# Will this change to a Trainium2 kernel pass its check?

The kernel runs 4 model parts in a row (falcon, t5enc, olmo, t5dec) on the 8 cores of one Trainium2 chip. It is written with Tile and Bass and kept as a source tree under src/, which a build step joins into one file. The check builds it, runs it in the instruction-level simulator with the race detector on, and compares the outputs with a reference. The source before the change passes.

## The change

~~~diff
--- a/src/common/handover.py
+++ b/src/common/handover.py
@@ -1,5 +1,4 @@
 from src.common.arena import BANKS, in_bytes
-from src.common.base import BF16, P
 from src.common.plan import PASSED
 class Rows:
     def __init__(self, tiles, per, width):
@@ -17,13 +16,6 @@
             mine = layer.mine(sync, out.shape[2])
             src = tile_.rearrange("p (g n) -> p g n", g=per)[:, :, mine]
             layer.stream.plain(out[:, per * n : per * n + per, :], src)
-    def keep(self, layer):
-        self.dram = layer.nc.dram_tensor(layer.name + "_x", [P * len(self), self.width], BF16)
-        for i in range(len(self)):
-            layer.stream.plain(self.dram[i * P : (i + 1) * P, :], self[i])
-    def own_rows(self, layer, out, n):
-        rows = self.dram.rearrange("(i r) d -> r i d", i=len(self))[layer.mine(layer.nc.sync, n), :, :]
-        layer.stream.plain(out, rows.rearrange("t i (b c) -> (t b) i c", b=P // n))
 class Step:
     def __init__(self, name, act, mbytes=0.0):
         self.name, self.act, self.mbytes = name, act, mbytes
--- a/src/olmo/attention.py
+++ b/src/olmo/attention.py
@@ -1,7 +1,7 @@
 from src.common.base import ALU, BF16, F32, P, cut_in, flat
 from src.common.exchange import BY_RANK, ROWS
 from src.common.norms import rsqrt_on_act, square_sum, sum_over_cores
-from src.common.psum import accumulate, add_turned, affine, turned
+from src.common.psum import accumulate, affine, turned
 from src.common.softmax import add_mask, exponents as exp_rows, row_max as max_rows
 from src.olmo.config import CW, D, E, EPS, H, KT, SM_SCALE
 def rope_tables(s, i, nm, g):
@@ -15,16 +15,8 @@
     v.tensor_tensor(out=sh[:, :, 0, :], in0=gh[:, :, 0, :], in1=sn, op=ALU.mult)
     minus = s.nsn[:, i, :].unsqueeze(1).to_broadcast([P, 2, 64])
     v.tensor_tensor(out=sh[:, :, 1, :], in0=gh[:, :, 1, :], in1=minus, op=ALU.mult)
-def channels(k):
-    h, j = divmod(k, 8)
-    return slice(1024 * h + j, 1024 * (h + 1), 8)
-def transpose_x(s, i, banks):
-    for q in range(4):
-        ps = s.bank(banks[q % len(banks)], [P, 4, P], F32, "xt")
-        add_turned(s.nc, ps, [s.x[i][:, channels(4 * q + j)] for j in range(4)], s.const.ident[:], True, True)
-        affine(s.nc, "act" if q % 2 else "dve", s.xT[:, 4 * q : 4 * q + 4, i * P : (i + 1) * P], ps[:])
 def project(s, ps, m, i, ks=range(KT)):
-    pairs = [(s.xT[:, k, i * P : (i + 1) * P], s.w[m][k]) for k in ks]
+    pairs = [(s.x[i][:, k, :], s.w[m][k]) for k in ks]
     accumulate(s.nc, ps[:], pairs, start=ks[0] == 0, stop=ks[-1] == KT - 1)
 def sum_squares(s, ps, i, j):
     square_sum(s.nc, s.tile("junk", [P, CW])[:], ps[:], s.stat[:, 2 * i + j : 2 * i + j + 1])
@@ -46,7 +38,7 @@
     nc.tensor.transpose(ps[:], s.stat[:], s.const.identf[:])
     row = s.sbuf("statT", [4, P], F32)
     affine(nc, "act", row[:], ps[:])
-    s.ex.gather(name, s.ssq_all[:], row[:], **ROWS)
+    s.ex.broadcast(name, s.ssq_all[:], row[:], **ROWS)
 def qk_scales(s, bank):
     ps = s.bank(bank, [P, 4], F32, "tot")
     first = sum_over_cores(s.nc, ps[:], s.ssq_all[:], s.sel4[:])
--- a/src/olmo/kernel.py
+++ b/src/olmo/kernel.py
@@ -4,9 +4,9 @@
 from src.common.psum import affine
 from src.olmo.attention import (
     exponents, heads_T, mix_heads, normalize, open_scores, probs_T, project, qk_scales, rope_tables, rotate, row_max,
-    scale_keys, scale_queries, scores, send_statistics, sum_squares, transpose_x,
+    scale_keys, scale_queries, scores, send_statistics, sum_squares,
 )
-from src.olmo.config import CW, KT, NT, T, TOK
+from src.olmo.config import CW, KT, NT, T
 from src.olmo.ffn import down, down_late_last, finish_hidden, gate_up, gate_up_open
 from src.olmo.final import (
     fold, norm_and_add, rows_for_all, rows_for_rank0, square_rows, store_rows_for_all, sum_partials,
@@ -17,28 +17,26 @@
     DEPTH, State, down_loads, early_steps, gate_up_loads, landings, load_pool_library, load_wo, make_late_constants,
     tiles,
 )
-from src.t5enc.plan import spare_landings
+from src.t5enc.plan import own_rows as own_rows_before, spare_landings
 def make(program, before):
     s = State(program)
     take(s, before, "o")
     return s, early_steps(s, before)
 def queries_keys_values(s, before, tail):
     take_over(s, before, "g", (EARLY_HEAP, *HEAPS))
-    tiles(s, before.rows, spare_landings(before))
+    tiles(s, before.turned, spare_landings(before))
     s.ex.open(sets(tail.sets), landings(s, tail.landings))
+    for i in range(NT):
+        s.ex.broadcast("own", s.xown[:, i, :], own_rows_before(before, i), group="own", rearrange="R (S t) c -> S (t R) c")
+    s.ex.arrive("own")
     load_pool_library(s)
     s.nc.scalar.preload_act_table_set("natural_log_exp_and_others")
     affine(s.nc, "act", s.nsn[:], s.sn, -1.0)
-    transpose_x(s, 0, (4, 5, 6, 7))
     q = [s.bank(0, [P, CW], F32, "q0")]
-    s.keep_warm(2, 2)
-    project(s, q[0], "w_q", 0, range(0, 8))
-    transpose_x(s, 1, (4, 5, 6, 7))
+    project(s, q[0], "w_q", 0)
     v = s.vps = [s.bank(4 + i, [P, CW], F32, f"v{i}") for i in range(NT)]
     load_wo(s)
     s.stream.load(gate_up_loads(s, 2), depth=DEPTH)
-    s.x.keep(s)
-    project(s, q[0], "w_q", 0, range(8, KT))
     sum_squares(s, q[0], 0, 0)
     for i in range(NT):
         rope_tables(s, i, "q", s.gq)
@@ -59,10 +57,13 @@
     s.stream.load(gate_up_loads(s, 3), depth=DEPTH)
     tail("W2")
     project(s, v[0], "w_v", 0, range(0, 4))
+    s.ex.settle("own")
     send_statistics(s, 6, "ssq")
     project(s, v[0], "w_v", 0, range(4, KT))
     s.nc.scalar.copy(s.v[0][:], v[0][:])
-    tail("D3 T3", *lent(s, 7, 6))
+    tail("D3", *lent(s, 7, 6))
+    s.ex.arrive("ssq", hold=True)
+    tail("T3")
 def lent(s, *banks):
     return [s.bank(n, [P, 512], name="tail") for n in banks]
 def attention(s):
@@ -133,7 +134,6 @@
     s.stream.load(gate_up_loads(s, 4) + down_loads(s, (0, 1, 3)), after=s.sent, depth=DEPTH)
     take(s, before, "d")
     early[0].act(None)
-    s.x.own_rows(s, s.sbuf("xown", [P, NT, CW])[:], TOK)
     gate_up(s, first, range(0, 6), slice(P, T))
     gate_up_open(s, second)
     gate_up(s, second, range(0, 6))
--- a/src/olmo/oproj.py
+++ b/src/olmo/oproj.py
@@ -22,8 +22,8 @@
 def x_part(s, i, qs, banks):
     for q, b in zip(qs, banks):
         ps = s.x2ps[i, q] = s.bank(b, [P, 4, P], F32, "x2")
-        blocks = [s.x[i][:, r * CW + h : (r + 1) * CW : 2] for r in (2 * q, 2 * q + 1) for h in range(2)]
-        add_turned(s.nc, ps, blocks, s.const.ident[:], True, False)
+        x = s.x[i][:, 4 * q : 4 * q + 4, :]
+        s.nc.tensor.matmul(ps[:], s.const.ident[:], x, start=True, stop=False, skip_group_check=True)
 def y_norm(s, i):
     v = s.nc.vector
     ya = s.y_all[i]
--- a/src/olmo/plan.py
+++ b/src/olmo/plan.py
@@ -18,14 +18,15 @@
         40, y_all0=4160, y_all1=4160, part_all0=4096, y_own0=544, y_own1=544,
         ssq_all=512, part_all1_0=1024, part_all1_1=1024,
     ),
-    **in_a_row(163, xT=8192, wo=8192, qT=1024, kT=1024, v0=512, v1=512),
+    **in_a_row(171, wo=8192, qT=1024, kT=1024, v0=512, v1=512),
+    "xown": 182,
     **in_a_row(72, qr0=1024, qr1=1024, kr0=1024, kr1=1024),
 })
 EARLY_HEAP, HEAPS, LATE_HEAP = (76, 84), ((188, 192), (193.25, 194)), (24, 28)
 GU_STEPS = ("g0 u0 g1 u1", "g2 u2", "g3 u3", "g4", "u4 g5 u5 g6 u6")
 sets = lambda more: Block(
-    ["ssq", "mix0", "mix1", "y0", "y1", "part0", "part1", "part13", "rows0", *more],
-    groups=["parts", "y", "rows"],
+    ["own", "ssq", "mix0", "mix1", "y0", "y1", "part0", "part1", "part13", "rows0", *more],
+    groups=["own", "parts", "y", "rows"],
     like=dict(y0="ssq", part0="mix0", part1="mix1", rows0="ssq"),
 )
 
--- a/src/olmo/tiles.py
+++ b/src/olmo/tiles.py
@@ -32,6 +32,7 @@
     ones_where(g, fold[:, 8:], [[-1, P]], 0, 8, range(0, P * N_CORES, P))
 def tiles(s, x, mixed):
     s.x = x
+    s.sbuf("xown", [P, NT, CW])
     s.sbuf("ssq_all", [4 * N_CORES, P], F32)
     s.mix_all = [view.rearrange("p r (h t) -> p r h t", h=H) for view in mixed]
     s.y_all = s.several("y_all", NT, [P, N_CORES, YW], F32)
@@ -40,7 +41,6 @@
     s.part_all1 = s.several("part_all1_", 4, [P, 512])
     s.rows_all, s.out_all = (flat(t[:]).bitcast(BF16)[:, 0:D] for t in s.y_all)
     s.out_all = cut_in(s.out_all, N_CORES)
-    s.sbuf("xT", [P, KT, T])
     s.sbuf("stat", [P, 4], F32)
     s.sbuf("rsc", [P, 4], F32)
     s.sbuf("qT", [P, H, T])
@@ -53,7 +53,7 @@
         out=s.rsc[:, 0:1], in0=s.const.minus_half[:, 0:1], scalar1=1.0, scalar2=None, op0=ALU.mult
     )
 def landings(s, more):
-    shared = [s.ssq_all, *s.y_all, *s.y_own, s.part_all0, *s.part_all1]
+    shared = [s.xown, s.ssq_all, *s.y_all, *s.y_own, s.part_all0, *s.part_all1]
     return [t[:] for t in shared] + more
 def early_steps(s, before):
     s.w, s.wgu, s.wgu_tile, s.wd = {}, {}, {}, {}
@@ -77,11 +77,11 @@
     return loads
 def attention_weights(s, m):
     n = ("w_q", "w_k", "w_v").index(m)
-    src = s.ins[m].rearrange("(h p k) n -> h p k n", p=P, k=8)
+    src = s.ins[m].rearrange("(h r p j) n -> h p r (j n)", h=2, p=P, j=2)
     loads, s.w[m] = [], {}
     for h in range(2):
         t = s.over(f"{m}{h}", [P, 8, CW], kib=8 * n + 4 * h)
-        loads.append(Load(t[:], src[h]))
+        loads.append(Load(t[:].rearrange("p (r j) n -> p r (j n)", j=2), src[h], [t[:]]))
         s.w[m] |= {8 * h + k: t[:, k, :] for k in range(8)}
     return loads
 def load_wo(s):
--- a/src/t5enc/ffn.py
+++ b/src/t5enc/ffn.py
@@ -1,11 +1,11 @@
-from src.common.base import ACTF, ALU, P, cut_in, flat
+from src.common.base import ACTF, ALU, BF16, P, cut_in, flat
 from src.common.exchange import BY_RANK
-from src.common.psum import accumulate, add_turned, affine, product, times_row
+from src.common.psum import accumulate, add_turned, affine, product, times_row, turned
 from src.common.routes import rows_to_rank0, store_on_rank0
 from src.common.sections import gated_tiles
 from src.common.stream import cut
-from src.t5enc.config import DC, NF, NT, N_NEXT
-from src.t5enc.plan import out_view, part_view, ssq_group, xy_view
+from src.t5enc.config import DC, NF, NT
+from src.t5enc.plan import out_view, own_rows, part_view, ssq_group, xy_view
 from src.t5enc.wo import ffn_columns
 def ffn_up(e, i, j):
     nc, bank = e.nc, e.next_bank()
@@ -66,13 +66,13 @@
     add(half[:, 0:2, :], half[:, 0:2, :], half[:, 2:4, :])
     add(half[:, 0, :], half[:, 0, :], half[:, 1, :])
     add(own_rows(e, i), half[:, 0, :], e.res[i][:])
-def own_rows(e, i):
-    return e.outp[i % 2][:] if i < N_NEXT else out_view(e, i)[:, 0, :]
 def send_out(e, i):
-    if i < N_NEXT:
-        e.ex.gather(("out", i), out_view(e, i), own_rows(e, i), **BY_RANK)
-    else:
-        rows_to_rank0(e.ex, ("out", i), own_rows(e, i), lambda r: out_view(e, i)[:, r, :])
+    rows_to_rank0(e.ex, ("out", i), own_rows(e, i), lambda r: out_view(e, i)[:, r, :])
+def send_turned(e, i):
+    view = cut_in(e.next_bank()[:].bitcast(BF16)[:, 0 : 2 * P], 2)
+    blocks = [own_rows(e, i)[:, j:DC:2] for j in range(2)]
+    turned(e.nc, view, blocks, e.const.ident[:], cut_in(e.xtp[i][:], 2), "act")
+    e.ex.gather(("xt", i), xy_view(e, i), e.xtp[i][:], **BY_RANK)
 def store_out(e, i):
     store_on_rank0(e, cut(e.out[i * P : (i + 1) * P, :], flat(out_view(e, i)), 1024))
 
--- a/src/t5enc/kernel.py
+++ b/src/t5enc/kernel.py
@@ -6,10 +6,10 @@
 from src.common.sections import Relay
 from src.t5enc.attention import attend, mix, normalize, scores, softmax, transpose_p
 from src.t5enc.config import KT_D, NF, NT
-from src.t5enc.ffn import combine, down, ffn_unit, ffn_up, send_out, send_partials, store_out
+from src.t5enc.ffn import combine, down, ffn_unit, ffn_up, send_out, send_partials, send_turned, store_out
 from src.t5enc.plan import (
     ATTENTION, FEED_FORWARD, FREE_BANK, HAND_OVER, HAND_OVER_BANKS, O_BANK, PT_BANKS, SCORE_BANKS, SETS, START,
-    START_BANKS, TAIL_SETS, in_blocks, landings,
+    START_BANKS, TAIL_SETS, landings, tail_landings,
 )
 from src.t5enc.project import first_k, project_qk, project_v, row_broadcast, row_stats, scale_qk, transpose_x
 from src.t5enc.tiles import (
@@ -55,7 +55,7 @@
 class Tail:
     sets = TAIL_SETS
     def __init__(self, e):
-        self.e, self.steps, self.landings = e, feed_forward_steps(e), in_blocks(e)
+        self.e, self.steps, self.landings = e, feed_forward_steps(e), tail_landings(e)
     def __call__(self, script, *banks):
         self.e.use_banks(banks)
         run_script(script, self.steps)
@@ -130,6 +130,7 @@
         "T": lambda i: send_partials(e, i),
         "C": lambda i: combine(e, i),
         "R": lambda i: send_out(e, i),
+        "B": lambda i: send_turned(e, i),
         "W": lambda i: store_out(e, i),
     }
 
--- a/src/t5enc/plan.py
+++ b/src/t5enc/plan.py
@@ -13,7 +13,7 @@
     block=100, block2=120, block3=132, scratch=139, w_u=163, bias=183, v=201.875,
     **in_a_row(
         183, gu0=512, gu1=512, gu2=512, gl0=256, gl1=256, gl2=256, rb2_0=512, rb2_1=512,
-        outp0=512, outp1=512, sst0=512, sst1=512, res0=512, res1=512,
+        xtp0=512, xtp1=512, sst0=512, sst1=512, res0=512, res1=512,
     ),
 ))
 BLOCK, BLOCK2, BLOCK3, SCRATCH = 20 * 1024, 12 * 1024, 7 * 1024, 24 * 1024
@@ -45,9 +45,11 @@
 START_BANKS = (5, 6, 7, 0, 1, 2, 3, 4)
 PT_BANKS, O_BANK, FREE_BANK, SCORE_BANKS = (0, 1), 2, 3, (4, 6)
 HAND_OVER_BANKS = (4, 5, 6, 7, 3)
-KINDS = dict(mix=NT, xy=NT, part=3, out=2, ssq=len(SSQ_GROUPS))
+KINDS = dict(mix=NT, xy=NT, part=3, out=2, xt=N_NEXT, ssq=len(SSQ_GROUPS))
 SETS = Block([(kind, i) for kind, n in KINDS.items() for i in range(n)])
 TAIL_SETS = [(kind, i) for kind in ("part", "out") for i in range(KINDS[kind], NT)]
+def tail_landings(e):
+    return [e.block("part", 0), e.block2("part", 2), e.xyraw[:, 0, 0:16]]
 def landings(e):
     return in_blocks(e) + [t[:] for t in (e.mix01, *e.xy, *e.ssq)]
 def in_blocks(e):
@@ -63,7 +65,9 @@
 def xy_view(e, i):
     return cut_in(e.xy[i][:], 8)
 def out_view(e, i):
-    return xy_view(e, i) if i < N_NEXT else part_view(e, i - 2)
+    return (e.block("part", 0), e.block2("part", 2))[i] if i < N_NEXT else part_view(e, i - 2)
+def own_rows(e, i):
+    return out_view(e, i)[:, 0, :]
 def ssq_group(i):
     return next(n for n, group in enumerate(SSQ_GROUPS) if i in group)
 def ssq_view(e, i):
@@ -82,6 +86,6 @@
     A8 M3 A9 N4 P10 P11 X1 M4 A10 A11 F0 N5 O2 O3 M5
 """
 FEED_FORWARD = """
-    F1 X2 F2 F3 X3 O4 O5 X4 F4 X5 G1 Z0 Z1 Z2 Z5 D0 T0 G2 C0 R0 Z3 D1 T1 G3 C1 R1 Z6 W0 D2 T2 G4 W1 Z7 Z4 G5
+    F1 X2 F2 F3 X3 O4 O5 X4 F4 X5 G1 Z0 Z1 Z2 Z5 D0 T0 G2 C0 R0 Z3 D1 T1 B0 G3 C1 R1 Z6 W0 D2 T2 B1 G4 W1 Z7 Z4 G5
 """
 
--- a/src/t5enc/tiles.py
+++ b/src/t5enc/tiles.py
@@ -1,7 +1,7 @@
 from concourse import bass
 from src.common.arena import Region, Turns, in_bytes
-from src.common.base import F32, P
-from src.common.handover import Rows, load_step
+from src.common.base import F32, P, cut_in
+from src.common.handover import load_step
 from src.common.layer import Layer
 from src.common.norms import in_runs
 from src.common.softmax import exponents
@@ -52,11 +52,11 @@
     e.nmax, e.rinv = t("nmax", [P, 2 * 2 * NT], F32), t("rinv", [P, NT, HEADS], F32)
 def landing_tiles(e):
     e.xy = e.several("xy", NT, [P, 16 * P])
-    e.rows = Rows([t[:] for t in e.xy[:N_NEXT]], 1, D)
+    e.turned = [cut_in(t[:], KT_D) for t in e.xy[:N_NEXT]]
     e.ssq = [e.tile(f"ssq_in{n}", [P, 8 * 32 * len(group)]) for n, group in enumerate(SSQ_GROUPS)]
 def ffn_tiles(e):
     e.gu, e.gl, e.rb2 = e.several("gu", 3, [P, 2 * P]), e.several("gl", 3, [P, P]), e.several("rb2_", 2, [P, P], F32)
-    e.hid, e.outp = e.several("hid", NT, [P, NF * P]), e.several("outp", 2, [P, DC])
+    e.hid, e.xtp = e.several("hid", NT, [P, NF * P]), e.several("xtp", N_NEXT, [P, 2 * P])
     e.sst = e.several("sst", 2, [P, 8 * 32])
 def constants(e):
     nc = e.nc
~~~

## Review

The change moves the transposition of x from the olmo layer into the t5enc feed-forward and adds a broadcast named own. The broadcast of own, its arrive and settle, and the new arrive of ssq rest on src/common/exchange.py. How do gather, broadcast, arrive and hold count and wait?

~~~text
$ cat -n src/common/exchange.py | sed -n '1,80p'
1	from contextlib import ExitStack
2	from concourse import bass
3	from src.common.base import CORES, ENG, WHOLE_CHIP
4	from src.common.ordering import follow, note_own_send, skip_own_sends, skip_triggers
5	from src.common.routes import address, arms
6	BY_RANK = dict(repeat="R p f -> S p R f")
7	ROWS = dict(repeat="R p f -> S (R p) f")
8	SPREAD = dict(repeat="R (i j) f -> S (R i) (j f)", sizes={"i": 16, "j": 8})
9	class Block:
10	    def __init__(self, sets, groups=(), like=()):
11	        self.sets, self.groups, self.like = list(sets), list(groups), dict(like)
12	        assert len(set(self.sets)) == len(self.sets) and set(self.like) <= set(self.sets)
13	        self.slots = len(self.sets) - len(self.like) + len(self.groups)
14	class Set:
15	    def __init__(self, slot):
16	        self.slot, self.triggers = slot, []
17	        self.forget()
18	    def expect(self, count, into, ranks=range(CORES)):
19	        for rank in ranks:
20	            self.owed[rank] += count
21	            self.into[rank].append(into)
22	    def forget(self):
23	        self.owed, self.into = dict.fromkeys(range(CORES), 0), {r: [] for r in range(CORES)}
24	class Group:
25	    def __init__(self, slot):
26	        self.slot, self.due, self.sources = slot, dict.fromkeys(range(CORES), 0), {r: [] for r in range(CORES)}
27	    def note(self, rank, source, count):
28	        self.due[rank] += count
29	        self.sources[rank].append(source)
30	class Exchange:
31	    def __init__(self, tc):
32	        self.tc, self.nc, self.cc, self._open = tc, tc.nc, None, None
33	    def open(self, block, landings):
34	        assert self._open is None, "the block before is still open"
35	        self._open, landings = ExitStack(), list(landings)
36	        self.cc = self._open.enter_context(
37	            self.tc.collective(replica_groups=WHOLE_CHIP, sems=block.slots, shared_outs=landings)
38	        )
39	        free, self._sets = iter(self.cc.sems), {}
40	        for name in block.sets:
41	            shared = name in block.like
42	            self._sets[name] = Set(self._sets[block.like[name]].slot if shared else next(free))
43	        self._groups = {name: Group(next(free)) for name in block.groups}
44	    def close(self):
45	        for name in self._groups:
46	            self.settle(name)
47	        owing = [name for name, one in self._sets.items() if any(one.owed.values())]
48	        assert not owing, f"nobody awaits {owing}"
49	        self._open.close()
50	        self._open = None
51	    def broadcast(self, name, dst, src, *, group=None, **pattern):
52	        one, group = self._sets[name], group and self._groups[group]
53	        one.expect(self.cc.remote_dma_broadcast_einops(
54	            dst, src, remote_sem=one.slot, local_sem=group.slot if group else None, **pattern
55	        ), dst)
56	        one.triggers.append(self.cc.last_trigger.ins)
57	        note_own_send(self.tc, self.cc.last_trigger.ins)
58	        if group:
59	            for rank in range(CORES):
60	                group.note(rank, src, self.nc.gpsimd.remote_dma_broadcast_local_sem_inc)
61	    def arrive(self, name, into=None, hold=False):
62	        one = self._sets[name]
63	        owed, landed = set(one.owed.values()), one.into[0]
64	        assert len(owed) == 1, f"{name} brings the cores different counts: {one.owed}"
65	        one.forget()
66	        return self.cc.wait_inc(one.slot, *owed, acquire=landed if into is None else into, block_collective=hold)
67	    def arrive_on(self, rank, *names):
68	        for one in (self._sets[name] for name in names):
69	            self.cc.wait_inc(one.slot, one.owed[rank], acquire=one.into[rank])
70	    def forget(self, *names):
71	        for name in names:
72	            self._sets[name].forget()
73	    def gather(self, name, dst, src, **how):
74	        self.broadcast(name, dst, src, **how)
75	        return self.arrive(name)
76	    def skip_own(self, name, inst):
77	        skip_triggers(self.tc, inst.ins, self._sets[name].triggers)
78	    def send(self, name, moves, *, group=None, then=None, apart=False, behind=()):
79	        group, plans = group and self._groups[group], {rank: moves(rank) for rank in range(CORES)}
80	        set_of = lambda rank: self._sets[name(rank) if callable(name) else name]
~~~

Exchange.gather calls broadcast and then arrive, with hold left at False, and arrive passes hold to wait_inc as block_collective. The file goes on past the first 80 lines. How does the remainder carry groups?

~~~text
$ cat -n src/common/exchange.py | sed -n '81,119p'
81	        for rank, plan in plans.items():
82	            lanes = [engine for engines, _, _ in plan for engine in engines]
83	            assert len(set(lanes)) == len(lanes), (rank, lanes)
84	            for engines, src, to in plan:
85	                for dst_rank, landing in to:
86	                    set_of(rank).expect(len(engines), landing, [dst_rank])
87	                if group:
88	                    group.note(rank, src, len(engines))
89	        for arm, rank in arms(self.tc, [ENG.Pool]):
90	            sem, fused = set_of(rank).slot.sem, []
91	            for engines, src, to in plans[rank]:
92	                found = [(landing, *address(arm, dst_rank, engines)) for dst_rank, landing in to]
93	                into = [bass.Dst(landing, rid=rid, pnc=pnc, write_sem=sem) for landing, rid, pnc, _ in found]
94	                fused.append(bass.RemoteDMATransfer(dma_engine_mask=found[0][3], srcs=[src], dsts=into))
95	            if fused:
96	                sent = self.cc.remote_dma_fused(fused, local_sem=group.slot if group else None)
97	                if apart:
98	                    skip_own_sends(self.tc, sent.ins, "it shares no bytes with the broadcasts before it")
99	                for one in behind:
100	                    follow(self.tc, sent.ins, one.ins, "leave the DMA engines to the loads")
101	            if then:
102	                then(rank)
103	    def settle(self, name):
104	        group = self._groups[name]
105	        due, group.due = group.due, dict.fromkeys(range(CORES), 0)
106	        if not any(due.values()):
107	            return
108	        sources, group.sources = group.sources, {r: [] for r in range(CORES)}
109	        def wait(count, aps):
110	            return self.cc.wait_inc(group.slot, count, acquire_for_writing=aps, block_collective=True)
111	        if len(set(due.values())) == 1:
112	            every = []
113	            for ap in (ap for r in range(CORES) for ap in sources[r]):
114	                if not any(ap is one for one in every):
115	                    every.append(ap)
116	            return wait(due[0], every)
117	        for _, rank in arms(self.tc, [ENG.Pool]):
118	            if due[rank]:
119	                wait(due[rank], sources[rank])
~~~

Broadcast with a group counts a local semaphore that settle awaits. Where do the tiles of the encoder lie, which blocks do they overlap, and what are the offsets of outp, xy, block and block2?

~~~text
$ cat -n src/t5enc/plan.py | sed -n '1,80p'
1	from src.common.arena import in_a_row, places, slots
2	from src.common.base import BF16, F32, P, cut_in
3	from src.common.exchange import Block
4	from src.t5enc.config import DC, KT_D, NT, N_NEXT, N_PB, N_PT, N_SN, SSQ_GROUPS, T
5	EARLY_HEAP, HEAP = (31, 32), (194, 201.875)
6	PLACES = places(dict(
7	    w_k=0, w_q=8, w_v=16, qt=28,
8	    w_d0=0, w_d1=16,
9	    xy=32,
10	    w_o=56, w_g=64, kt=84, xres=87, **in_a_row(90, mixq0=512, mixq1=512, mixt0=512, mixt1=512),
11	    mix01=92, hid=92,
12	    **in_a_row(92, res2=512, res3=512, res4=512, res5=512),
13	    block=100, block2=120, block3=132, scratch=139, w_u=163, bias=183, v=201.875,
14	    **in_a_row(
15	        183, gu0=512, gu1=512, gu2=512, gl0=256, gl1=256, gl2=256, rb2_0=512, rb2_1=512,
16	        outp0=512, outp1=512, sst0=512, sst1=512, res0=512, res1=512,
17	    ),
18	))
19	BLOCK, BLOCK2, BLOCK3, SCRATCH = 20 * 1024, 12 * 1024, 7 * 1024, 24 * 1024
20	IN_BLOCK = dict(
21	    mix=(slots(0, NT - 2, 4096), [8, 2 * P], BF16),
22	    xt=((0,), [KT_D // 2, T], BF16),
23	    pout=(slots(0, 2, 4096), [8, DC], BF16),
24	    half=((8192,), [4, DC], F32),
25	    part=((12288, 16384), [8, DC], BF16),
26	    rb=((12288,), [T], F32),
27	    xs=((16384,), [NT, DC], BF16),
28	)
29	IN_BLOCK2 = dict(
30	    xt=((0,), [KT_D // 2, T], BF16),
31	    part=(slots(0, 3, 4096), [8, DC], BF16),
32	)
33	IN_BLOCK3 = dict(
34	    part=((0,), [8, DC], BF16),
35	    xyraw=((4096,), [2, T], BF16),
36	)
37	_PB = N_SN * T * 4
38	_PT = _PB + N_PB * T * 2
39	IN_SCRATCH = dict(
40	    sn=(slots(0, N_SN, T * 4), [T], F32),
41	    pb=(slots(_PB, N_PB, T * 2), [NT, P], BF16),
42	    pt=(slots(_PT, N_PT, T * 2), [NT, P], BF16),
43	    junk=((_PT,), [8 * DC], BF16),
44	)
45	START_BANKS = (5, 6, 7, 0, 1, 2, 3, 4)
46	PT_BANKS, O_BANK, FREE_BANK, SCORE_BANKS = (0, 1), 2, 3, (4, 6)
47	HAND_OVER_BANKS = (4, 5, 6, 7, 3)
48	KINDS = dict(mix=NT, xy=NT, part=3, out=2, ssq=len(SSQ_GROUPS))
49	SETS = Block([(kind, i) for kind, n in KINDS.items() for i in range(n)])
50	TAIL_SETS = [(kind, i) for kind in ("part", "out") for i in range(KINDS[kind], NT)]
51	def landings(e):
52	    return in_blocks(e) + [t[:] for t in (e.mix01, *e.xy, *e.ssq)]
53	def in_blocks(e):
54	    return [e.xs[:, NT - 1, DC - 16 :], e.xt[1][:, 0, 0:16], e.xyraw[:, 0, 0:16]]
55	def part_view(e, i):
56	    if i in (0, NT - 1):
57	        return e.block("part", 1 if i == 0 else 0)
58	    return e.block2("part", i - 1) if i < 4 else e.block3("part")
59	def mix_view(e, i):
60	    return e.block("mix", i - 2) if i > 1 else e.mix01[:, i, :].rearrange("p (r f) -> p r f", r=8)
61	def spare_landings(e):
62	    return [e.block("part", 0), e.block2("part", 0)]
63	def xy_view(e, i):
64	    return cut_in(e.xy[i][:], 8)
65	def out_view(e, i):
66	    return xy_view(e, i) if i < N_NEXT else part_view(e, i - 2)
67	def ssq_group(i):
68	    return next(n for n, group in enumerate(SSQ_GROUPS) if i in group)
69	def ssq_view(e, i):
70	    n = ssq_group(i)
71	    view = e.ssq[n][:].rearrange("p (r k c) -> p r k c", r=8, c=32)
72	    return view[:, :, SSQ_GROUPS[n].index(i), :]
73	START = """
74	    T0 U0 B1 T1 U1 B1 K0 T2 R0 K1 E R1 U2 E T3 K2 R2 E U3 T4 K3 R3 U4 E T5 K4 R4 K5 E U5
75	    R5 E Q0 V0
76	"""
77	ATTENTION = """
78	    L0 S0 Q2 S1 Q1 P0 V5 S2 V1 P1 V4 S3 V3 P2 S4 V2 L1 P3 S5 A0 Q3 A1 N0 P4 M0 A2 P5 S6 Q4 S7 A3 N1
79	    Q5 P6 M1 S8 A4 Y0 P7 Y3 A5 S9 N2 O0 P8 A6 X0 S10 H1 A7 M2 N3 P9 S11 O1
80	"""
~~~

The encoder plan gives the memory map and scripts. How do the feed-forward functions of the encoder write, send and store the rows that the change now turns?

~~~text
$ cat -n src/t5enc/ffn.py | sed -n '1,77p'
1	from src.common.base import ACTF, ALU, P, cut_in, flat
2	from src.common.exchange import BY_RANK
3	from src.common.psum import accumulate, add_turned, affine, product, times_row
4	from src.common.routes import rows_to_rank0, store_on_rank0
5	from src.common.sections import gated_tiles
6	from src.common.stream import cut
7	from src.t5enc.config import DC, NF, NT, N_NEXT
8	from src.t5enc.plan import out_view, part_view, ssq_group, xy_view
9	from src.t5enc.wo import ffn_columns
10	def ffn_up(e, i, j):
11	    nc, bank = e.nc, e.next_bank()
12	    gate_and_up(e, bank, i, j)
13	    n = NF * i + j
14	    gu, g = e.gu[n % 3], e.gl[n % 3]
15	    def activate():
16	        times_row(nc, cut_in(gu[:], 2), cut_in(bank[:, 0 : 2 * P], 2), e.rb2[i % 2][:])
17	        nc.scalar.activation(out=g[:], in_=gu[:, 0:P], func=ACTF.Gelu_apprx_tanh)
18	    def gate():
19	        nc.vector.tensor_tensor(hid_column(e, i, j), g[:], gu[:, P : 2 * P], ALU.mult)
20	    return activate, gate
21	def gate_and_up(e, bank, i, j):
22	    xy = xy_view(e, i).rearrange("p r (m t) -> p (r m) t", m=2)
23	    for half, w in ((0, e.w_g), (1, e.w_u)):
24	        last = product(e.nc, bank[:, half * P : (half + 1) * P], w[:, :, j * P : (j + 1) * P], xy)
25	    return last
26	def hid_column(e, i, j):
27	    return e.hid[i][:, j * P : (j + 1) * P]
28	def ffn_unit(e, i):
29	    nc, banks = e.nc, [e.next_bank() for _ in range(NF)]
30	    done = {
31	        ("sum", NF): [e.w_g, e.w_u, e.xy[i]],
32	        ("scale", NF): [*banks, e.rb2[i % 2]],
33	        ("gate", NF): [],
34	        ("product", NF): [*e.gu, *e.gl, e.hid[i]],
35	    }
36	    if i + 1 < NT:
37	        done["product", 3] = [e.ssq[ssq_group(i + 1)], e.sst[(i + 1) % 2]]
38	    gu, gl = lambda j: e.gu[j % 3], lambda j: e.gl[j % 3]
39	    with e.relay.section(done):
40	        gated_tiles(
41	            e.relay, nc, NF, 3,
42	            products=lambda j: gate_and_up(e, banks[j], i, j),
43	            scale=lambda j: times_row(nc, cut_in(gu(j)[:], 2), cut_in(banks[j][:, 0 : 2 * P], 2), e.rb2[i % 2][:]),
44	            activate=lambda j: nc.scalar.activation(out=gl(j)[:], in_=gu(j)[:, 0:P], func=ACTF.Gelu_apprx_tanh),
45	            multiply=lambda j: nc.vector.tensor_tensor(hid_column(e, i, j), gl(j)[:], gu(j)[:, P : 2 * P], ALU.mult),
46	            beside=lambda j: ffn_columns(e, i + 1) if j == 3 and i + 1 < NT else None,
47	        )
48	def down(e, i):
49	    nc, out, bank = e.nc, flat(e.block("pout", i)), e.next_bank()
50	    residual = [e.xyraw[:, m, i * P : (i + 1) * P] for m in range(2)]
51	    add_turned(nc, cut_in(bank[:, 0:DC], 2), residual, e.const.ident[:], True, True)
52	    e.res[i] = e.tile(f"res{i}", [P, DC])
53	    affine(nc, "act", e.res[i][:], bank[:, 0:DC])
54	    for n in range(4):
55	        bank, cols = e.next_bank(), slice(512 * n, 512 * n + 512)
56	        pairs = ((hid_column(e, i, k), e.w_d[k][:, cols]) for k in range(NF))
57	        e.last_matmul = accumulate(nc, bank[:], pairs)
58	        affine(nc, "dve" if n == 3 else "act", out[:, cols], bank[:])
59	def send_partials(e, i):
60	    e.ex.broadcast(("part", i), part_view(e, i), e.block("pout", i), rearrange="R p S f -> S p R f")
61	    e.ex.arrive(("part", i))
62	def combine(e, i):
63	    part, half = part_view(e, i), e.block("half")
64	    add = lambda out, a, b: e.nc.vector.tensor_tensor(out, a, b, ALU.add)
65	    e.arrived = add(half, part[:, 0:4, :], part[:, 4:8, :])
66	    add(half[:, 0:2, :], half[:, 0:2, :], half[:, 2:4, :])
67	    add(half[:, 0, :], half[:, 0, :], half[:, 1, :])
68	    add(own_rows(e, i), half[:, 0, :], e.res[i][:])
69	def own_rows(e, i):
70	    return e.outp[i % 2][:] if i < N_NEXT else out_view(e, i)[:, 0, :]
71	def send_out(e, i):
72	    if i < N_NEXT:
73	        e.ex.gather(("out", i), out_view(e, i), own_rows(e, i), **BY_RANK)
74	    else:
75	        rows_to_rank0(e.ex, ("out", i), own_rows(e, i), lambda r: out_view(e, i)[:, r, :])
76	def store_out(e, i):
77	    store_on_rank0(e, cut(e.out[i * P : (i + 1) * P, :], flat(out_view(e, i)), 1024))
~~~

The encoder's ffn.py shows senders and combiner. In the changed plan xown takes 182 to 183 KiB, and out_view(0) becomes block part 0, where mix 5 lies too. Hazards: block part 0 against mix 5 and mix0, block2 part 2 against part 3, semaphore count. Where is mix 5 read from block part 0, and on which engine?

~~~text
$ cat -n src/t5enc/wo.py | sed -n '1,58p'
1	from src.common.base import ACTF, ALU, BF16, P, cut_in
2	from src.common.exchange import BY_RANK
3	from src.common.norms import rows_of
4	from src.common.psum import accumulate, affine, product, transposes
5	from src.t5enc.config import N_XY, SSQ_GROUPS
6	from src.t5enc.plan import mix_view, ssq_group, ssq_view, xy_view
7	from src.t5enc.project import row_broadcast, rstd_of
8	def residual_t(e, i):
9	    view = e.next_bank()[:].bitcast(BF16)[:, 0 : 6 * P]
10	    blocks = [e.xs[:, i + k, m * P : (m + 1) * P] for m in range(2) for k in range(3)]
11	    transposes(e.nc, cut_in(view, 6), blocks, e.const.ident[:])
12	    affine(e.nc, "dve", e.xres[:, :, i * P : (i + 3) * P], cut_in(view, 2))
13	def project_o(e, i):
14	    nc, bank = e.nc, e.next_bank()
15	    mix = mix_view(e, i).rearrange("p r (j t) -> p (r j) t", j=2)
16	    for m in range(2):
17	        cols = slice(m * P, (m + 1) * P)
18	        product(nc, bank[:, cols], e.w_o[:, :, cols], mix)
19	    tokens = slice(i * P, (i + 1) * P)
20	    xy = e.xyraw[:, :, tokens]
21	    nc.vector.tensor_tensor(xy, cut_in(bank[:, 0 : 2 * P], 2), e.xres[:, :, tokens], ALU.add)
22	    pay = e.xyp[i % N_XY]
23	    for m in range(2):
24	        affine(nc, "dve", pay[:, m * P : (m + 1) * P], xy[:, m, :], e.g_m[:, m : m + 1])
25	    sq = e.sq[i % N_XY]
26	    nc.scalar.activation(out=cut_in(sq[:], 2), in_=xy, func=ACTF.Square)
27	def send_xy(e, i):
28	    nc = e.nc
29	    e.ex.broadcast(("xy", i), xy_view(e, i), e.xyp[i % N_XY][:], **BY_RANK)
30	    e.ex.arrive(("xy", i))
31	    sq = e.sq[i % N_XY]
32	    bank = e.next_bank()
33	    accumulate(nc, bank[:, 0:1], ((sq[:, m * P : (m + 1) * P], e.const.ones[:, 0:1]) for m in range(2)))
34	    n = ssq_group(i)
35	    col, rows, k = e.ssqcol[i % 2], e.ssqrow[n], SSQ_GROUPS[n].index(i)
36	    nc.vector.tensor_copy(col[:, 0:1], bank[:, 0:1])
37	    nc.vector.transpose(rows[:, 32 * k : 32 * k + 32], col[:])
38	    if i == SSQ_GROUPS[n][-1]:
39	        landing = cut_in(e.ssq[n][:], 8)
40	        e.ex.broadcast(("ssq", n), landing[0:P:32], rows[0:P:32, :], **BY_RANK)
41	        e.ex.arrive(("ssq", n), [e.ssq[n][:]])
42	def ffn_columns(e, i):
43	    e.nc.vector.transpose(cut_in(e.sst[i % 2][:], 8), ssq_view(e, i))
44	def ffn_stats(e, i):
45	    part, n = e.sst[i % 2][:].rearrange("p (r c) -> p c r", r=8)[:, 0, :], 8
46	    while n > 1:
47	        n //= 2
48	        total = e.ssq2[:, 8 * i + n : 8 * i + 2 * n]
49	        e.nc.gpsimd.tensor_tensor(total, part[:, 0:n], part[:, n : 2 * n], ALU.add)
50	        part = total
51	    if i < 2:
52	        rstd_of(e, part, e.rstd2[:, i : i + 1], e.split2[:, 2 * i : 2 * i + 2])
53	    else:
54	        rstd_of(e, part, e.colf[:, 0:1])
55	def ffn_row(e, i):
56	    row_broadcast(e, e.split2[:, 2 * i : 2 * i + 2], e.rb2[i % 2][:])
57	def ffn_row_on_pool(e, i):
58	    rows_of(e.nc, e.colf, e.rb2[i % 2], e.rowf)
~~~

The wo.py lines show the projection of the mix: mix 5 is read by project_o's matmuls. Which places in src/ still use names that the change removes or rebinds, such as outp, Rows, keep, own_rows, xown, xT, TOK or in_blocks?

~~~text
$ grep -rnE 'outp\b|Rows\(|\.keep\(|own_rows|xown|s\.xT|TOK\b|in_blocks|\bBF16, P\b|import.*Rows' src
src/common/handover.py:2:from src.common.base import BF16, P
src/common/handover.py:24:    def own_rows(self, layer, out, n):
src/common/layer.py:3:from src.common.base import BF16, P
src/common/stream.py:1:from src.common.base import BF16, P, row_bytes
src/t5dec/memory.py:1:from src.common.base import BF16, P
src/olmo/config.py:12:TOK = P // N_CORES
src/olmo/final.py:3:from src.common.handover import Rows
src/olmo/final.py:7:from src.olmo.config import CW, D, EPS, N_CORES, TOK
src/olmo/final.py:27:    s.rows = Rows([s.rows_all], 1, D)
src/olmo/final.py:34:        at = P + lo * TOK
src/olmo/final.py:35:        out = s.out[at : at + n * TOK, :].rearrange("(r t) (b c) -> (t b) r c", t=TOK, b=8)
src/olmo/attention.py:25:        affine(s.nc, "act" if q % 2 else "dve", s.xT[:, 4 * q : 4 * q + 4, i * P : (i + 1) * P], ps[:])
src/olmo/attention.py:27:    pairs = [(s.xT[:, k, i * P : (i + 1) * P], s.w[m][k]) for k in ks]
src/olmo/oproj.py:47:def own_rows(s, i):
src/olmo/oproj.py:52:        out=s.late[:, i, :], in0=yo[:, 0:YC].bitcast(BF16), scalar=ss[:], in1=s.xown[:, i, :], op0=ALU.mult, op1=ALU.add
src/olmo/tiles.py:7:from src.olmo.config import CW, D, E, F, H, KT, N_CORES, NT, T, TOK, YW
src/olmo/tiles.py:72:    loads += [Load(gm[8 * t : 8 * t + 8, :], blocks, [gm[:]]) for t in range(TOK)]
src/olmo/kernel.py:9:from src.olmo.config import CW, KT, NT, T, TOK
src/olmo/kernel.py:14:from src.olmo.oproj import o_project, own_rows, own_sums, x_part, y_norm, y_part
src/olmo/kernel.py:40:    s.x.keep(s)
src/olmo/kernel.py:136:    s.x.own_rows(s, s.sbuf("xown", [P, NT, CW])[:], TOK)
src/olmo/kernel.py:169:    own_rows(s, 0)
src/olmo/kernel.py:190:    own_rows(s, 1)
src/falcon/mlp.py:70:            nc.vector.tensor_tensor(k.own_rows[s][:, cut], acc[:, :width], rest[:, cut], ALU.add)
src/falcon/mlp.py:97:            k.ex.gather(name, k.landed[s][:], k.own_rows[s][:], group="rows", **BY_RANK)
src/falcon/mlp.py:100:            rows_to_rank0(k.ex, name, k.own_rows[s][:, cut], landing, group="rows", quick=width <= P)
src/falcon/plan.py:4:from src.common.handover import Rows
src/falcon/plan.py:48:    k.own_rows = [*k.several("own_rows", NS - 1, [P, DC], at="mix_src"), k.landed[NS - 1][:, 0, :]]
src/falcon/plan.py:49:    k.rows = Rows([flat(t[:]) for t in k.landed[: NS - 1]], 2, D)
src/t5enc/project.py:1:from src.common.base import ALU, BF16, P, cut_in
src/t5enc/plan.py:52:    return in_blocks(e) + [t[:] for t in (e.mix01, *e.xy, *e.ssq)]
src/t5enc/plan.py:53:def in_blocks(e):
src/t5enc/attention.py:1:from src.common.base import BF16, P, cut_in, flat
src/t5enc/ffn.py:68:    add(own_rows(e, i), half[:, 0, :], e.res[i][:])
src/t5enc/ffn.py:69:def own_rows(e, i):
src/t5enc/ffn.py:70:    return e.outp[i % 2][:] if i < N_NEXT else out_view(e, i)[:, 0, :]
src/t5enc/ffn.py:73:        e.ex.gather(("out", i), out_view(e, i), own_rows(e, i), **BY_RANK)
src/t5enc/ffn.py:75:        rows_to_rank0(e.ex, ("out", i), own_rows(e, i), lambda r: out_view(e, i)[:, r, :])
src/t5enc/wo.py:1:from src.common.base import ACTF, ALU, BF16, P, cut_in
src/t5enc/tiles.py:4:from src.common.handover import Rows, load_step
(44 lines in all)
~~~

The grep over src/, on the source before the change, prints 40 of its 44 matches. How does the end of olmo/kernel.py use own_rows?

~~~text
$ cat -n src/olmo/kernel.py | sed -n '145,194p'
145	def down_and_final(s, early, start):
146	    s.nc.scalar.preload_act_table_set("natural_log_exp_and_others")
147	    s.late = s.tile("late", [P, 4, CW], F32)
148	    s.junk, s.oss, s.fs = s.tile("junk", [P, CW]), s.several("oss", NT, [P, 1], F32), s.several("fs", NT, [P, 2], F32)
149	    s.part = [[s.over(f"part{i}_{n}", [P, 512], kib=12 + 4 * i + n) for n in range(4)] for i in range(NT)]
150	    s.sbuf("rows0", [P, CW])
151	    def send_part(n, name, cols=slice(0, 512)):
152	        into, rows = s.part_all1[n][:, cols], s.part[1][n][:, cols]
153	        s.ex.broadcast(name, into, rows, group="parts", rearrange="R (S t) f -> S (R t) f")
154	    s.own_ss = {}
155	    down_late_last(s, 0, (0, 1, 2), (0, 1, 2))
156	    for n in range(4):
157	        if n == 3:
158	            down(s, 0, n, (n,))
159	        for b in (2 * n, 2 * n + 1):
160	            cols = slice((b - 2 * n) * CW, (b - 2 * n + 1) * CW)
161	            rows = s.part[0][n][:, cols]
162	            s.ex.broadcast("part0", s.part_all0[b::8, :, :], rows, group="parts", rearrange="R (S t) c -> S t R c")
163	    s.ex.arrive("part0")
164	    for n in range(2):
165	        down(s, 1, n, (5 + n,))
166	        send_part(n, "part1")
167	    square_rows(s, sum_partials(s, 2), 0)
168	    own_sums(s, 0, 7)
169	    own_rows(s, 0)
170	    norm_and_add(s, 0, 3, s.rows0[:])
171	    rows_for_all(s)
172	    down(s, 1, 2, (5, 6))
173	    send_part(2, "part1")
174	    s.ex.arrive("part1")
175	    for c in range(2):
176	        down(s, 1, 3, (7, 2), c)
177	        send_part(3, "part13", slice(c * CW, (c + 1) * CW))
178	    s.ex.arrive("part13")
179	    s.nc.gpsimd.memset(s.out_all[0:1, 0, 0:1], 0.0)
180	    early[1].act(s.ex.settle("rows"))
181	    start()
182	    store_rows_for_all(s)
183	    s.ex.close()
184	def last_sums(s, bank):
185	    s.bank = bank
186	    own_sums(s, 1, 2)
187	    fo = s.bank(3, [P, CW], F32, "fo")
188	    for n in range(4):
189	        fold(s, fo, n)
190	    own_rows(s, 1)
191	    square_rows(s, fo[:], 1)
192	def last_rows(s):
193	    norm_and_add(s, 1, 5, s.out_all[:, 0, :])
194	    rows_for_rank0(s)
~~~

xown falls at 182 KiB, while olmo/kernel.py lines 184 to 191 read xown in own_rows(s, 1) after the close. What does the next layer, t5dec, do before last_sums?

~~~text
$ cat -n src/t5dec/kernel.py | sed -n '1,80p'
1	from src.common.arena import in_bytes
2	from src.common.base import ALU, F32, P, flat
3	from src.common.exchange import ROWS
4	from src.common.handover import take, take_banks, take_over
5	from src.common.psum import idle
6	from src.common.routes import gather_direct, rows_to_rank0, store_on_rank0
7	from src.t5dec.config import (
8	    C, DOWN_AHEAD, DOWN_BEHIND, FINE, KD, KF, N_CORES, RT, T, UNITS_A, UNITS_B, UNITS_C, WARM_MIX2, WARM_U2, WARM_X,
9	)
10	from src.t5dec.cross import HALF, cross_attention, half
11	from src.t5dec.ffn import down_matmuls, ffn_banks, ffn_hidden, ffn_matmuls, residual_by_token
12	from src.t5dec.memory import OWN_TILES, memory_tile, memory_units, share_tiles
13	from src.t5dec.plan import EARLY_HEAP, HEAPS, LATE_HEAP, SETS, State, by_core, down, early_steps, ffn
14	from src.t5dec.project import gained, project_residual, square_sums, token_inv_rms
15	from src.t5dec.self_attention import (
16	    act_copy, broadcast_tokens, dve_scaled, gains, pick_x_columns, self_mix, self_probT, self_qk, self_scores,
17	    self_softmax, self_v, x_scales, x_squares, x_transposed,
18	)
19	def make(program, before):
20	    st = State(program)
21	    return st, early_steps(st, before)
22	def _tiles(st):
23	    sb = st.sb
24	    for n in range(OWN_TILES, RT):
25	        memory_tile(st, n)
26	    for name in ("mix1_all", "u1_all"):
27	        sb(name, [P, N_CORES, 2, T])
28	    st.mix2_all = st.several("mix2_all", 2, [P, N_CORES, 2, HALF])
29	    st.u2_all = st.several("u2_all", 2, [P, N_CORES, T])
30	    st.hid_all = st.several("hid_all", 5, [P, N_CORES, T])
31	    for name in ("rows1", "rows2"):
32	        sb(name, [N_CORES, T], F32)
33	    sb("outg", [P, N_CORES, C])
34	    st.arriving = [*(st.t[n] for n in ("mix1_all", "u1_all", "rows1", "rows2")), *st.mix2_all, *st.u2_all, *st.hid_all]
35	    sb("v", [P, RT, C])
36	    st.nc.vector.memset(sb("onesf", [P, P], F32)[:], 1.0)
37	def slots(t):
38	    return t.rearrange("p r m t -> p (r m) t")
39	def start(st, before):
40	    take(st, before, "down")
41	    take_banks(st, before, (0, 2), (4, 5))
42	    st.space.heap(*in_bytes(EARLY_HEAP))
43	    st.t["x"] = before.rows[0]
44	    gains(st, "g_a", [P, KD], "o (p k) -> o k p", 0)
45	    idle(st.nc, st.bank(1, [P, 4, P], name="warm")[:], st.const.ident, WARM_X)
46	    x_squares(st)
47	    x_transposed(st, (4, 1))
48	def self_attention(st, before, last_sums, last_rows):
49	    take_over(st, before, "rows", HEAPS, banks=((2, 4), (5, 8)))
50	    st.use_banks((6, 7), (1, 0), dve=5)
51	    _tiles(st)
52	    pick_x_columns(st)
53	    self_qk(st, "qsT", "wq", 2, act_copy(st))
54	    x_scales(st, 5)
55	    landings = [*st.arriving, *(st.t[f"memT{n}"] for n in range(OWN_TILES, RT)), st.t["outg"]]
56	    st.ex.open(SETS, [*(t[:] for t in landings), before.out_all])
57	    self_qk(st, "ksT", "wk", 3, dve_scaled(st))
58	    memory_units(st, UNITS_A[0])
59	    scores = self_scores(st)
60	    prob, sums = self_softmax(st, scores)
61	    self_v(st, 0)
62	    memory_units(st, UNITS_A[1])
63	    pT, rq = self_probT(st, prob, sums)
64	    memory_units(st, UNITS_A[2])
65	    mix1 = self_mix(st, pT, rq)
66	    gather_direct(st, "mix1", mix1[:], st.t["mix1_all"], "mix1")
67	    st.stream.load(ffn(st, 0) + ffn(st, 1) + by_core(st, "wco") + ffn(st, 2))
68	    st.stream.load(ffn(st, 3), fine=FINE)
69	    memory_units(st, UNITS_B[0])
70	    last_sums()
71	    memory_units(st, UNITS_B[1])
72	    last_rows()
73	    st.space.more_heap(*in_bytes(*LATE_HEAP))
74	    st.stream.load(down(st, DOWN_AHEAD), fine=FINE)
75	    memory_units(st, UNITS_B[2])
76	    share_tiles(st, range(OWN_TILES), "wcv")
77	    st.ex.settle("mix1")
78	    def send_u1(m, u):
79	        if m == 1:
80	            gather_direct(st, "u1", u[:], st.t["u1_all"], "gathered")
~~~

The decoder's kernel shows its steps around last_sums. Which decoder tiles lie between 139 and 183 KiB, and does any cover 182 to 183?

~~~text
$ cat -n src/t5dec/plan.py | sed -n '1,80p'
1	from src.common.arena import Turns, places
2	from src.common.base import BF16, F32, P, flat
3	from src.common.exchange import Block
4	from src.common.handover import Step, take
5	from src.common.layer import Layer
6	from src.common.ordering import skip_own_sends
7	from src.common.plan import TOP
8	from src.common.psum import accumulate, product
9	from src.common.stream import Load, by_partition
10	from src.t5dec.config import C, D, FINE, FL, KD
11	PLACES = places({
12	    "wq": 92, "wk": 100, "wck": 108, "g_a_row": 132,
13	    "wcq": 0, "wv": 56, "wcv": 64, "wo": 72, "kT": 80,
14	    **{f"mem{n}": 163 + 4 * n for n in range(4)},
15	    "g_c_row": 179, "g_m_row": 179.5,
16	    **{f"memT{n}": at for n, at in enumerate((139, 143, 147, 151, 155, 159, 84, 88))},
17	    "hT": 16, "squares": 20, "wco": 16,
18	    "mix1_all": 116, "u1_all": 8, "mix2_all": 201.875, "u2_all": 26, "outg": 132, "rows1": 136, "rows2": 136.5,
19	    "hid_all0": 12, "hid_all1": 14, "hid_all2": 36, "hid_all3": 38, "hid_all4": 50,
20	    "wg0": 92, "wu0": 97, "wg1": 102, "wu1": 56,
21	    "wg2": 163, "wu2": 168, "wg3": 173, "wu3": 178,
22	    **{f"wd{n}": at for n, at in enumerate((40, 42.5, 45, 47.5, 72, 74.5, 84, 86.5))},
23	    "cs_p0": 108, "cs_p1": 110, "cs_p2": 112, "cs_p3": 114,
24	    "cs_junk": 77, "cs_pT0": 116, "cs_pT1": 118, "cs_pT2": 2, "cs_pT3": 4,
25	    **{f"{name}{n}": 147 + 0.5 * (3 * n + i) for n in range(5) for i, name in enumerate(("gs", "gl", "us"))},
26	})
27	EARLY_HEAP = (32, 36)
28	HEAPS = ((30, 32), (137, 139), (187, 192), (194, 197), (199, 200.0625), (200.84375, 201.875), (205.875, TOP))
29	LATE_HEAP = ((24, 26), (52.125, 56), (183, 187), (197, 199))
30	SETS = Block(
31	    ["mix1", "u1", "q1", *(f"mem{n}" for n in range(4)), "mix20", "mix21", "u20", "u21", "q2",
32	     *(f"h{n}" for n in range(5)), "out0", "out1", "near", "far"],
33	    groups=["mix1", "mem", "gathered"],
34	)
35	class State(Layer):
36	    def __init__(self, program):
37	        super().__init__(program, "t5dec", 3, PLACES)
38	        self.copies = []
39	    def use_banks(self, transposes, units, dve):
40	        self.mem_banks, self.unit_bank, self.mem_dve = transposes, Turns(units).next, dve
41	    def once(self, name, shape, dtype=BF16):
42	        return self.t[name] if name in self.t else self.sb(name, shape, dtype)
43	    def ps(self, name, index, shape, dtype=F32):
44	        return self.bank(index, shape, dtype, name)
45	    def sums(self, out, pairs, **how):
46	        return accumulate(self.nc, out, pairs, each=lambda inst: skip_own_sends(self.tc, inst.ins), **how)
47	    def product(self, out, w, x, ks=None, **how):
48	        return product(self.nc, out, w, x, ks, each=lambda inst: skip_own_sends(self.tc, inst.ins), **how)
49	def square(st, name):
50	    t = st.sb(name, [P, KD, C])
51	    return [Load(flat(t[:]), flat(by_partition(st.ins[f"{name[0]}_{name[1:]}"])), [t[:]])]
52	def by_core(st, name):
53	    t = st.sb(name, [P, KD, C])
54	    rows = st.ins[f"{name[0]}_{name[1:]}"].rearrange("(r q m) n -> q r (m n)", q=P, m=2)
55	    return [Load(t[:].rearrange("q (r m) n -> q r (m n)", m=2), rows, [t[:]])]
56	def row(st, name, n):
57	    t = st.sb(f"{name}_row", [1, n])
58	    return [Load(t[:], st.ins[name].rearrange("(o c) -> o c", o=1))]
59	def mem(st, n):
60	    t = st.sb(f"mem{n}", [P, D])
61	    return [Load(t[:], st.ins["mem"][P * n : P * n + P, :])]
62	def ffn(st, n):
63	    loads = []
64	    for name, src in (("wg", "w_gate"), ("wu", "w_up")):
65	        t = st.sb(f"{name}{n}", [P, 4, FL])
66	        rows = st.ins[src].rearrange("(r q m) c -> q r (m c)", q=P, m=2)[:, 2 * n : 2 * n + 2, :]
67	        loads.append(Load(t[:].rearrange("q (r m) c -> q r (m c)", m=2), rows, [t[:]]))
68	    return loads
69	def down(st, parts):
70	    loads = []
71	    for n in parts:
72	        t = st.sb(f"wd{n}", [P, 5, C])
73	        rows = st.ins["w_down"][FL * n : FL * n + FL, :].rearrange("(q i) c -> q (i c)", i=5)
74	        loads.append(Load(flat(t[:]), rows, [t[:]]))
75	    return loads
76	def first_loads(st):
77	    return [*row(st, "g_a", D), *square(st, "wq"), *square(st, "wk")]
78	def more_loads(st):
79	    loads = [*square(st, "wv"), *mem(st, 0), *square(st, "wck"), *mem(st, 1), *row(st, "g_c", C), *row(st, "g_m", C)]
80	    return [*loads, *mem(st, 2), *mem(st, 3), *by_core(st, "wo"), *square(st, "wcv"), *by_core(st, "wcq")]
~~~

plan.py of the decoder puts wu3 at 178 KiB with shape [P, 4, FL]; line 68 of its kernel loads ffn(st, 3) before last_sums() at line 70, while xown at 182 KiB is still to be read by own_rows(s, 1). FL is not printed yet. Which documentation lines describe what happens when a tile is used after another tile took its place?

~~~text
$ grep -rnE 'overlap|releas|offset=|manual_schedule' docs
(library or docs, not printed)
~~~

The documentation grep pointed to docs/trainium-docs/programming-models/02-tile.md from line 48, where the first write of a hand-placed tile is held until the tiles written before on its bytes have been used for the last time. Does a later read of the earlier tile block the new one for ever, or read its bytes?

~~~text
$ cat -n docs/trainium-docs/programming-models/02-tile.md | sed -n '44,84p'
(library or docs, not printed)
~~~

Those lines of 02-tile.md treat tiles placed by hand and what the tiles of a pool wait for when that pool takes over bytes that released pools held. What is FL in the decoder's config, that is the width of wu3 from 178 KiB?

~~~text
$ cat -n src/t5dec/config.py | sed -n '1,39p'
1	from src.common.base import ALL, P
2	from src.common.base import CORES as N_CORES
3	T = 128
4	D = 2048
5	S = 1024
6	HD = 64
7	HL = 4
8	C = HL * HD
9	FF = 5120
10	FL = FF // N_CORES
11	KD = D // P
12	KF = FF // P
13	RT = S // P
14	EPS = 1e-06
15	def input_shard_spec():
16	    cols = (None, ALL)
17	    return {
18	        "w_q": cols,
19	        "w_k": cols,
20	        "w_v": cols,
21	        "w_o": cols,
22	        "w_cq": cols,
23	        "w_ck": cols,
24	        "w_cv": cols,
25	        "w_co": cols,
26	        "w_gate": cols,
27	        "w_up": cols,
28	        "w_down": cols,
29	        "mem": ("hbm", None),
30	        "g_c": (ALL,),
31	        "g_m": (ALL,),
32	    }
33	UNITS_A = ("X", "t0", "*1")
34	UNITS_B = ("c", "T1 K0", "K1 T2 K2 T3 K3 G")
35	UNITS_C = ("V0", "V1 V2 V3 K4 K5 V4 K6 V5 K7")
36	UNITS_X = ("v6 w6", "v7 w7", "", "")
37	WARM_X, WARM_MIX2, WARM_U2 = 2, 9, 7
38	FINE = 2560
39	DOWN_AHEAD, DOWN_BEHIND = (0, 1, 2, 3), (4, 5, 6, 7)
~~~

config.py gives FF 5120, and 02-tile.md line 48 says that a tile placed with offset= holds its first write until earlier-written tiles on its bytes have been used for the last time. The wait of wu3 for xown is weighed with memory.py and stream.py not read. Does the changed kernel pass?

## Verdict

1. The encoder sends rows 0 and 1 to rank 0 only, turns them on PE and gathers them into xy; olmo reads them directly and receives xown by broadcast.
2. Layout: xy holds channel 256R+2p+j at block 2R+j; attention_weights loads the same order, and x_part adds blocks 4q to 4q+3. Consistent.
3. Block part 0 also holds mix 5. project_o reads it on PE before D0, and R0 follows part 0 from every core through combine. xy0 and xy1 are read before the same partials.
4. mix0 and part 3 overwrite the row sources. tail_landings names both views; settle("own") precedes the ssq broadcast, and arrive("ssq", hold=True) precedes T3.
5. Main risk: xown (182 to 183 KiB) lies under wu3, 178 KiB plus 4*640*2 bytes, that is to 183. kernel.py line 68 loads wu3 before last_sums at line 70 reads xown. 02-tile.md line 48 makes that write wait for the last use. No cycle was seen; the load is likely on SP, and mem3 (175 to 179) likely makes wu3 wait already. stream.py and memory.py were not read, so this stays open.
6. The number of semaphore slots rises by two in the encoder's block and in olmo's; its limit was not read, but the decoder's block takes 24. Likely it passes.

Forecast: passes.

## The check

~~~text
tile_stack_falcon_t5_olmo_t5dec.py: 49 modules, 3452 lines
Relative error of output 0 in the simulator: 4.741e-03
Relative error of output 1 in the simulator: 6.382e-03
Relative error of output 2 in the simulator: 7.224e-03
Relative error of output 3 in the simulator: 8.187e-03
1 passed
~~~

## What the pass rests on

The check passed with relative errors from 4.741e-03 to 8.187e-03, so the wait of wu3 for xown closed no cycle. T3 overwrites block2 part 2, from which own row 1 is read on each core; the ssq wait with hold stands before it. Which later instructions does a wait_inc with block_collective hold back?

~~~text
$ cat -n lib/concourse/tile.py | sed -n '755,830p'
(library or docs, not printed)
~~~

Which lines of the changed kernel.py hold settle, send_statistics, the ssq wait and T3?

~~~text
$ cat -n src/olmo/kernel.py | sed -n '25,72p'
25	def queries_keys_values(s, before, tail):
26	    take_over(s, before, "g", (EARLY_HEAP, *HEAPS))
27	    tiles(s, before.turned, spare_landings(before))
28	    s.ex.open(sets(tail.sets), landings(s, tail.landings))
29	    for i in range(NT):
30	        s.ex.broadcast("own", s.xown[:, i, :], own_rows_before(before, i), group="own", rearrange="R (S t) c -> S (t R) c")
31	    s.ex.arrive("own")
32	    load_pool_library(s)
33	    s.nc.scalar.preload_act_table_set("natural_log_exp_and_others")
34	    affine(s.nc, "act", s.nsn[:], s.sn, -1.0)
35	    q = [s.bank(0, [P, CW], F32, "q0")]
36	    project(s, q[0], "w_q", 0)
37	    v = s.vps = [s.bank(4 + i, [P, CW], F32, f"v{i}") for i in range(NT)]
38	    load_wo(s)
39	    s.stream.load(gate_up_loads(s, 2), depth=DEPTH)
40	    sum_squares(s, q[0], 0, 0)
41	    for i in range(NT):
42	        rope_tables(s, i, "q", s.gq)
43	        rope_tables(s, i, "k", s.gk)
44	    tail("C2 R2")
45	    rotate(s, q[0], "q", 0, s.qr[0])
46	    q.append(s.bank(2, [P, CW], F32, "q1"))
47	    project(s, q[1], "w_q", 1)
48	    sum_squares(s, q[1], 1, 0)
49	    rotate(s, q[1], "q", 1, s.qr[1])
50	    k = [s.bank(1, [P, CW], F32, "k0"), s.bank(3, [P, CW], F32, "k1")]
51	    project(s, k[0], "w_k", 0)
52	    sum_squares(s, k[0], 0, 1)
53	    rotate(s, k[0], "k", 0, s.kr[0])
54	    project(s, k[1], "w_k", 1)
55	    sum_squares(s, k[1], 1, 1)
56	    rotate(s, k[1], "k", 1, s.kr[1])
57	    s.stream.load(gate_up_loads(s, 3), depth=DEPTH)
58	    tail("W2")
59	    project(s, v[0], "w_v", 0, range(0, 4))
60	    s.ex.settle("own")
61	    send_statistics(s, 6, "ssq")
62	    project(s, v[0], "w_v", 0, range(4, KT))
63	    s.nc.scalar.copy(s.v[0][:], v[0][:])
64	    tail("D3", *lent(s, 7, 6))
65	    s.ex.arrive("ssq", hold=True)
66	    tail("T3")
67	def lent(s, *banks):
68	    return [s.bank(n, [P, 512], name="tail") for n in banks]
69	def attention(s):
70	    qk_scales(s, 6)
71	    kh = [scale_keys(s, i, s.kr[i]) for i in range(NT)]
72	    qh = [scale_queries(s, i, s.qr[i]) for i in range(NT)]
~~~

The docstring of wait_inc in tile.py says that with block_collective=True the wait itself keeps back later sends of its collective until the semaphore has its count; kernel.py lines 60 to 66 put settle, send_statistics, D3, the held ssq wait and T3 in this order. Does the race detector report a remote write of part 3 against the peer's own read once the hold is gone?

The held ssq wait at line 65 of kernel.py tells each core that every peer has executed settle("own") before its ssq broadcast, so each peer has finished reading row source 1 in block2 part 2. T3 at line 66 then writes part 3 there on the peers. Without the hold, T3 depends on D3's results, not on ssq, and its remote write is unordered with a peer's own broadcast read. A data race should fire. mix0 likely stays ordered, since its data come through the statistics.

~~~diff
--- a/src/olmo/kernel.py
+++ b/src/olmo/kernel.py
@@ -62,7 +62,7 @@
     project(s, v[0], "w_v", 0, range(4, KT))
     s.nc.scalar.copy(s.v[0][:], v[0][:])
     tail("D3", *lent(s, 7, 6))
-    s.ex.arrive("ssq", hold=True)
+    s.ex.arrive("ssq")
     tail("T3")
 def lent(s, *banks):
     return [s.bank(n, [P, 512], name="tail") for n in banks]
~~~

The race detector should stop the run with a RaceCondition between the remote write of part 3 into block2 and a peer's own broadcast reading row 1 from the same bytes.

~~~text
tile_stack_falcon_t5_olmo_t5dec.py: 49 modules, 3452 lines
E   concourse.bass_interp.WorkerRaceCondition: Worker process crashed during simulation: 2 (exit code 1), 3 (exit code 1), 4 (exit code 1), 5 (exit code 1), 6 (exit code 1), 7 (exit code 1), 8 (exit code 1)
E   Worker 2 raised bass_rust.RaceCondition: Multi-core race on block2_13843: prior op issued by core 1, current op issued by core 0 (detected on core 1)
E   WRITE(block2_13843) without proper synchronization with prior op READ(block2_13843) that updates collective_9_88 to 80, but this WRITE only waited on collective_9_88 >= 48. The prior op reads the source of core 1's remote-DMA group 67: 8 of 8 directions arrived; core 1 semaphore 140: arrival value 60, this WRITE is ordered after 56; core 6 semaphore 140: arrival value 68, this WRITE is ordered after 56; core 3 semaphore 140: arrival value 70, this WRITE is ordered after 56; core 4 semaphore 140: arrival value 70, this WRITE is ordered after 56; core 5 semaphore 140: arrival value 70, this WRITE is ordered after 56; core 2 semaphore 140: arrival value 70, this WRITE is ordered after 56; core 7 semaphore 140: arrival value 68, this WRITE is ordered after 56; core 0 semaphore 140: arrival value 68, this WRITE is ordered after 56 (semaphore values counted in increments since the start of the program).
E   Prior Instruction I-17649 :  PL RemoteDMABroadcastHostgenTriggerAnt out=[dt.bfloat16@xown_17623_set+256:[[512, 128], [1, 256]]] in=[dt.bfloat16@block2_13843_set+4096:[[6144, 128], [1, 256]]] contiguous_bytes=512 remote_sem=140 remote_sem_name=collective_23_88 local_sem_update=SyncUpdate(sync_type='semaphore', id=126, ant_name='collective_9_88', update_mode='sem-add-imm', update_value=16, update_reg=None) src_stride_d=4194304 src_stride_i=262144 src_stride_j=0 dst_stride_s=262144 dst_stride_i=2097152 dst_stride_j=0 dim_i=16 dim_j=1 dst_shared=False cce=0 cce_dtype=0 replica_group_size=8 port_peer_only=False  layer=timed_kernel
E   Current Instruction I-18238 :  PL RemoteDMABroadcastHostgenTriggerAnt wait:S[Activation_88]>=279 out=[dt.bfloat16@block2_13843_set+4096:[[6144, 128], [1, 2048]]] in=[dt.bfloat16@block_13842_set+2048:[[10240, 128], [1, 2048]]] contiguous_bytes=512 remote_sem=119 remote_sem_name=collective_2_88 local_sem_update=SyncUpdate(sync_type='semaphore', id=168, ant_name='DMAHOSTGEN1_88', update_mode='sem-add-imm', update_value=16, update_reg=None) src_stride_d=512 src_stride_i=262144 src_stride_j=0 dst_stride_s=512 dst_stride_i=262144 dst_stride_j=0 dim_i=128 dim_j=1 dst_shared=False cce=0 cce_dtype=0 replica_group_size=8 port_peer_only=False  layer=timed_kernel
E   Prior READ AP: PhysicalAccessPattern(ap=[[6144, 16], [1, 256]], offset=4096, dtype=dt.bfloat16, dynamic_ap_info=None, memref='block2_13843', memsetref='block2_13843_set', shape_register=None, bass_ap=None)
E   Current WRITE AP: PhysicalAccessPattern(ap=[[6144, 128], [1, 256]], offset=4096, dtype=dt.bfloat16, dynamic_ap_info=None, memref='block2_13843', memsetref='block2_13843_set', shape_register=None, bass_ap=None)
E   Shadow view of prior READ:2440
E   Shadow view of current WRITE:1482
E   Prior Instruction Traceback:
E     File "test_sim_stack_falcon_t5_olmo_t5dec.py", line 1161, in test_tile_stack_falcon_t5_olmo_t5dec
E       _rtest()
E     File "test_sim_stack_falcon_t5_olmo_t5dec.py", line 867, in test_tile_stack_falcon_t5_olmo_t5dec
E       _ret = tile_stack_falcon_t5_olmo_t5dec_kernel(tc, ins, outs)
E     File "src/main.py:18, in tile_stack_falcon_t5_olmo_t5dec_kernel
E       run(common_layer__Program(tc, ins, outs, sbuf, psum))
E     File "src/main.py:28, in run
E       olmo_kernel__queries_keys_values(c, b, tail)
E     File "src/olmo/kernel.py:30, in olmo_kernel__queries_keys_values
E       s.ex.broadcast("own", s.xown[:, i, :], t5enc_plan__own_rows(before, i), group="own", rearrange="R (S t) c -> S (t R) c")
E     File "src/common/exchange.py:53, in broadcast
E       one.expect(self.cc.remote_dma_broadcast_einops(
E     File "concourse/tile.py", line 989, in remote_dma_broadcast_einops
E     File "concourse/bass.py", line 830, in remote_dma_broadcast_einops
E   Current Instruction Traceback:
E     File "test_sim_stack_falcon_t5_olmo_t5dec.py", line 1161, in test_tile_stack_falcon_t5_olmo_t5dec
E       _rtest()
E     File "test_sim_stack_falcon_t5_olmo_t5dec.py", line 867, in test_tile_stack_falcon_t5_olmo_t5dec
E       _ret = tile_stack_falcon_t5_olmo_t5dec_kernel(tc, ins, outs)
E     File "src/main.py:18, in tile_stack_falcon_t5_olmo_t5dec_kernel
E       run(common_layer__Program(tc, ins, outs, sbuf, psum))
E     File "src/main.py:28, in run
E       olmo_kernel__queries_keys_values(c, b, tail)
E     File "src/olmo/kernel.py:66, in olmo_kernel__queries_keys_values
E       tail("T3")
E     File "src/t5enc/kernel.py:61, in __call__
E       common_ordering__run_script(script, self.steps)
E     File "src/common/ordering.py:19, in common_ordering__run_script
...
E       trigger = self.tc.nc.gpsimd.remote_dma_broadcast_einops(
E     File "concourse/bass.py", line 830, in remote_dma_broadcast_einops
E   (The other workers' errors are in this exception's `raised`, and on stderr.)
1 failed
~~~

## Why

In src/olmo/kernel.py the own broadcast reads row 1 from block2 part 2 on each core, where T3 later lands part 3. Each core settles own before its ssq broadcast and takes the held ssq wait before T3. By the docstring of wait_inc in lib/concourse/tile.py, block_collective=True makes Pool wait on the semaphore, so that this same collective's later sends are not issued before the count is reached. With the hold the check passed; with only the hold removed, worker 2 raised RaceCondition: core 0's T3 write met core 1's own read of row 1. The runs do not isolate settle("own") or tail_landings. T3's remote write passed where no own broadcast read those bytes, as before the change, or behind settle("own") and the ssq hold, and raced with that read present and the hold gone.

Read before the verdict: src/common/exchange.py:1-80, src/common/exchange.py:81-119, src/t5enc/plan.py:1-80, src/t5enc/ffn.py:1-77, src/t5enc/wo.py:1-58, src/olmo/kernel.py:145-194, src/t5dec/kernel.py:1-80, src/t5dec/plan.py:1-80, docs/trainium-docs/programming-models/02-tile.md:44-84, src/t5dec/config.py:1-39.
